# Will this change to a Trainium2 kernel pass its check?

The kernel runs 3 model parts in a row (tinystar, lstm, stablelm) on the 8 cores of one Trainium2 chip. It is written with Tile and Bass and kept as a source tree under src/, which a build step joins into one file. The check builds it, runs it in the instruction-level simulator with the race detector on, and compares the outputs with a reference. The source before the change passes.

## The change

~~~diff
--- a/src/duet.py
+++ b/src/duet.py
@@ -64,13 +64,13 @@
         low, high = (0, 1), (2, 3)
         return (
             (self.second_drive, self.pump(3), self.drive(1, low), self.turn(4)),
-            (self.drive(1, high), self.own_inputs, self.columns, self.pump(3), self.drive(2, low), self.turn(2), self.decode.prepare),
-            (self.product(0), self.drive(2, (2,)), self.first_rows, self.drive(2, (3,)), self.turned_rows(0), self.turn(4)),
+            (self.drive(1, high), self.own_inputs, self.columns, self.pump(4), self.drive(2, low), self.turn(2), self.decode.prepare),
+            (self.product(0), self.drive(2, (2,)), self.first_rows, self.pump(1), self.drive(2, (3,)), self.turned_rows(0), self.turn(4)),
             (self.pump(3), self.drive(3, low + high), self.turn(2)),
             (self.own_columns, self.pump(4), self.qkv(0), self.qkv(1), self.rotate),
-            (self.pump(3), self.queries, self.product(1), self.scores(0), self.turned_rows(1), self.rows(0)),
+            (self.pump(4), self.queries, self.product(1), self.scores(0), self.turned_rows(1), self.rows(0)),
             (self.pump(4), self.product(2), self.scores(1), self.scores(2), self.rows(1), self.weigh(0), self.weigh(1), self.rows(2), self.spread(0), self.spread(1)),
-            (self.pump(4), self.scores(3), self.rows(3), self.weigh(2), self.weigh(3), self.qkv(2), self.mixed(0), self.mixed(1), self.spread(2),
+            (self.scores(3), self.rows(3), self.weigh(2), self.weigh(3), self.qkv(2), self.mixed(0), self.mixed(1), self.spread(2),
              self.taken(0), self.finished(0), self.spread(3), self.mixed(2), self.mixed(3)),
         )
     def sends(self):
--- a/src/schedule.py
+++ b/src/schedule.py
@@ -33,7 +33,7 @@
         for load in loads:
             load.over(slots[slot])
     return [*first, *second[:3], w_back, w_in, h0a, h0b, b_in, w_own, *second[3:], c0, b_row, *keys[:12], *w_q, *keys[12:], *w_k,
-            *values[:8], *w_v, *values[8:], *w_o]
+            *values[:8], *w_v, *values[8:12], *w_o, *values[12:]]
 def run(tc, ins, outs):
     nc = tc.nc
     arena, lanes = Arena(nc), Lanes(tc, DMAS)
--- a/src/tinystar/layers.py
+++ b/src/tinystar/layers.py
@@ -14,5 +14,5 @@
         if l == 0:
             ffn.run(lanes, arena, c, p, l, stream, exchange, (1, 1, 0))
         else:
-            ffn.run(lanes, arena, c, p, l, stream, exchange, (2, 2, 0), y, tail, lambda s: keys.turn(s, 14))
+            ffn.run(lanes, arena, c, p, l, stream, exchange, (2, 3, 0), y, tail, lambda s: keys.turn(s, 14))
 
~~~

## Review

The change moves pump counts in src/duet.py, reorders loads in src/schedule.py and alters a tuple in src/tinystar/layers.py. How does src/schedule.py place the load slots, and in which order are the loads issued?

~~~text
$ cat -n src/schedule.py | sed -n '1,52p'
1	from src.common.arena import Arena
2	from src.common.consts import Consts
3	from src.common.exchange import Exchange
4	from src.common.order import Lanes
5	from src.common.stream import RING, Stream, split
6	from src.duet import Duet
7	from src.outputs import Outputs
8	from src.lstm import load as lstm_load
9	from src.lstm import start as lstm_start
10	from src.lstm.config import STEPS
11	from src.lstm.plan import Plan as LstmPlan
12	from src.stablelm import load as stablelm_load
13	from src.stablelm.keys import Keys
14	from src.stablelm.plan import Plan as StablelmPlan
15	from src.tinystar import layers as tinystar
16	from src.tinystar import load as tinystar_load
17	from src.tinystar.plan import Plan as TinystarPlan
18	SENDS = 2 + 2 * 2 + 2 + STEPS + 1 + 1 + STEPS // 2 + 2 + 2
19	DMAS = RING + 5
20	def all_loads(ins, c, ts, ls, sl):
21	    first, second = tinystar_load.loads(ins, ts, 0), tinystar_load.loads(ins, ts, 1)
22	    keys = stablelm_load.cache(sl.raw, ins["stablelm_k_past"], lambda out, src: split(out, src, 4))
23	    values = stablelm_load.cache(sl.values, ins["stablelm_v_past"], lambda out, src: split(out, src, 4))
24	    w_q, w_k, w_v, w_o = stablelm_load.weights(ins, sl)
25	    slots = ts.slots.tensors
26	    for i, load in enumerate(values[12:]):
27	        load.over(sl.keys[i])
28	    for i, slot in ((0, 5), (2, 2), (4, 3), (6, 4)):
29	        for load in values[i:i + 2]:
30	            load.over(slots[slot])
31	    w_back, w_in, h0a, h0b, c0, b_row, b_in, w_own = lstm_load.loads(ins, c, ls)
32	    for slot, loads in ((0, w_q), (1, w_k), (6, (c0, *w_v))):
33	        for load in loads:
34	            load.over(slots[slot])
35	    return [*first, *second[:3], w_back, w_in, h0a, h0b, b_in, w_own, *second[3:], c0, b_row, *keys[:12], *w_q, *keys[12:], *w_k,
36	            *values[:8], *w_v, *values[8:], *w_o]
37	def run(tc, ins, outs):
38	    nc = tc.nc
39	    arena, lanes = Arena(nc), Lanes(tc, DMAS)
40	    ts, ls, sl = TinystarPlan(arena), LstmPlan(arena), StablelmPlan(arena)
41	    stream = Stream(lanes)
42	    def first(s, c):
43	        tinystar_load.first(s, ins, c, ts, lanes.dma())
44	    c = Consts(lanes, arena, first, (*ts.rows, ls.b_in, sl.bias))
45	    outputs = Outputs(nc, outs, c.pid)
46	    stream.add(all_loads(ins, c, ts, ls, sl))
47	    keys, vectors = Keys(sl), [lanes.dma() for _ in range(2)]
48	    buffers = [*(t[:] for t in (*ts.kvall, *ts.htx, ts.partx, *ls.xt, *ls.state, sl.x, *sl.mixall, *sl.y2all)), *outputs.buffers()]
49	    with Exchange(tc, SENDS, buffers) as exchange:
50	        hand_over = lambda s, ready: lstm_start.turned(s, arena, c, ls, ready)
51	        tinystar.run(lanes, arena, c, ts, stream, exchange, ins, vectors, ls.y0, hand_over, keys)
52	        Duet(lanes, arena, c, ls, sl, keys, stream, exchange, ins, vectors[0]).run(outputs)
~~~

What does pump in src/duet.py do with its count, and which steps of the two models follow each pump in the phase lists?

~~~text
$ cat -n src/duet.py | sed -n '1,80p'
1	from src.common import norm
2	from src.common.order import Section
3	from src.common.types import Act
4	from src.common.warm import warm
5	from src.lstm import cell, project, start, steps
6	from src.stablelm import attend, heads, load, output
7	class Duet:
8	    def __init__(self, lanes, arena, c, ls, sl, keys, stream, exchange, ins, vectors):
9	        self.lanes, self.arena, self.c, self.ls, self.sl, self.stream, self.exchange = lanes, arena, c, ls, sl, stream, exchange
10	        self.keys, self.decode = keys, attend.Decode(lanes.nc, arena, c, sl)
11	        self.own, self.vectors, self.ins = lanes.dma(), vectors, ins
12	    def turn(self, n):
13	        return lambda s: self.keys.turn(s, n)
14	    def pump(self, n):
15	        return lambda s: self.stream.pump(s, n)
16	    def drive(self, i, quarters, step=(0, 1)):
17	        return lambda s: cell.drive(s, self.arena, self.c, self.ls, i, quarters, step)
18	    def second_drive(self, s):
19	        self.drive(0, range(4), (1,))(s)
20	    def columns(self, s):
21	        load.columns(s, self.arena, self.c, self.sl, 4)
22	    def warm(self, n):
23	        def piece(s):
24	            warm(s, self.arena, 5, self.c.ident[:], self.ls.w_back[:, 0, :], n)
25	            s.done(s.pe, self.c.ident)
26	        return piece
27	    def own_inputs(self, s):
28	        project.own_columns(s, self.c, self.ls, s.dve)
29	    def product(self, i):
30	        return lambda s: project.product(s, self.arena, self.c, self.ls, i, 7)
31	    def turned_rows(self, i):
32	        return lambda s: project.turned(s, self.arena, self.c, self.ls, i, 7)
33	    def first_rows(self, s):
34	        project.first_rows(s, self.arena, self.c, self.ls, 6)
35	    def statistics(self, s):
36	        heads.statistics(s, self.sl)
37	    def own_columns(self, s):
38	        load.own_input(s, self.c, self.sl, self.own)
39	    def qkv(self, part):
40	        return lambda s: heads.project(s, self.arena, self.c, self.sl, part)
41	    def rotate(self, s):
42	        heads.rotate(s, self.sl)
43	    def queries(self, s):
44	        heads.spread(s, self.arena, self.c, self.sl, self.decode)
45	    def scores(self, g):
46	        return lambda s: self.decode.scores(s, g)
47	    def rows(self, *groups):
48	        return lambda s: self.decode.rows(s, *groups)
49	    def weigh(self, g):
50	        return lambda s: self.decode.weigh(s, g)
51	    def spread(self, g):
52	        return lambda s: self.decode.spread(s, g)
53	    def mixed(self, g):
54	        return lambda s: self.decode.mix(s, g)
55	    def taken(self, half):
56	        def piece(s):
57	            self.decode.take(s, 2 * half)
58	            self.decode.take(s, 2 * half + 1)
59	            self.decode.new_weights(s, half)
60	        return piece
61	    def finished(self, half):
62	        return lambda s: self.decode.finish(s, half)
63	    def pieces(self):
64	        low, high = (0, 1), (2, 3)
65	        return (
66	            (self.second_drive, self.pump(3), self.drive(1, low), self.turn(4)),
67	            (self.drive(1, high), self.own_inputs, self.columns, self.pump(3), self.drive(2, low), self.turn(2), self.decode.prepare),
68	            (self.product(0), self.drive(2, (2,)), self.first_rows, self.drive(2, (3,)), self.turned_rows(0), self.turn(4)),
69	            (self.pump(3), self.drive(3, low + high), self.turn(2)),
70	            (self.own_columns, self.pump(4), self.qkv(0), self.qkv(1), self.rotate),
71	            (self.pump(3), self.queries, self.product(1), self.scores(0), self.turned_rows(1), self.rows(0)),
72	            (self.pump(4), self.product(2), self.scores(1), self.scores(2), self.rows(1), self.weigh(0), self.weigh(1), self.rows(2), self.spread(0), self.spread(1)),
73	            (self.pump(4), self.scores(3), self.rows(3), self.weigh(2), self.weigh(3), self.qkv(2), self.mixed(0), self.mixed(1), self.spread(2),
74	             self.taken(0), self.finished(0), self.spread(3), self.mixed(2), self.mixed(3)),
75	        )
76	    def sends(self):
77	        ls, sl, gather = self.ls, self.sl, self.exchange.gather
78	        rows = lambda i: lambda: self.exchange.to_first(self.outputs.rows(ls, i))
79	        tokens, store = lambda: self.outputs.tokens(self.exchange, ls), self.outputs
80	        return ((), (), (lambda: gather(sl.x[:], ls.first[:]),), (), (rows(0),), (), (rows(1), lambda: store.store_rows(0)), (tokens,))
~~~

In src/duet.py the pumps of lines 66 to 73 sum 3+3+3+4+3+4+4=24 before, and 3+4+1+3+4+4+4=23 after; src/schedule.py lines 26 to 34 lay values and weights over slots and keys. What does Stream.pump issue for each count, and what does the ring limit?

~~~text
$ cat -n src/common/stream.py | sed -n '1,45p'
1	RING = 10
2	RUN, LONG = 512, 1536
3	def split(out, in_, n):
4	    return [(out[:, i:i + n], in_[:, i:i + n]) for i in range(0, out.shape[1], n)]
5	class Load:
6	    def __init__(self, tensor, *copies, run=None):
7	        self.tensor, self.copies, self.names, self.run = tensor, copies, [tensor.name], run
8	    def over(self, *tensors):
9	        self.names += [t.name for t in tensors]
10	        return self
11	class Slots:
12	    def __init__(self, tensors):
13	        self.tensors, self.put, self.got = tensors, 0, 0
14	    def free(self, s, *tensors):
15	        s.hand(s.pe, *tensors)
16	        for t in tensors:
17	            s.give(t.name, s.pe)
18	    def load(self, view, run=RUN):
19	        self.put += 1
20	        t = self.tensors[(self.put - 1) % len(self.tensors)]
21	        return Load(t, *split(t[:], view, 1 if run == RUN else 2), run=run)
22	    def halves(self, low, high, run=RUN):
23	        load, n = self.load(low), 1 if run == RUN else 2
24	        half = load.tensor.shape[0] // 2
25	        return Load(load.tensor, *split(load.tensor[0:half], low, n), *split(load.tensor[half:], high, n), run=run)
26	    def take(self):
27	        self.got += 1
28	        return self.tensors[(self.got - 1) % len(self.tensors)]
29	class Stream:
30	    def __init__(self, lanes):
31	        self.lanes = lanes
32	        self.rings = [lanes.dma() for i in range(RING)]
33	        self.loads, self.sent = [], 0
34	    def add(self, loads):
35	        self.loads += loads
36	    def pump(self, s, n=1):
37	        for load in self.loads[self.sent:self.sent + n]:
38	            lane = self.rings[self.sent % RING]
39	            s.sp.wait(lane, lane.n)
40	            s.claim(s.sp, *load.names)
41	            for out, in_ in load.copies:
42	                s.load(lane, out, in_, run=load.run)
43	            s.hand(lane, load.tensor)
44	            s.arrivals.setdefault(load.tensor.name, []).append((lane, lane.n))
45	            self.sent += 1
~~~

The previous lines in src/schedule.py and src/duet.py did not show how waits are produced; Section is imported from src/common/order.py. How do Lanes and Section order reads and writes, and what does done record?

~~~text
$ cat -n src/common/order.py | sed -n '1,76p'
1	class Lane:
2	    def __init__(self, engine, sem):
3	        self.engine, self.sem, self.n, self.seen = engine, sem, 0, {}
4	    def mark(self, inst, by=1):
5	        inst.then_inc(self.sem, by)
6	        self.n += by
7	        return self.n
8	    def wait(self, other, n):
9	        if n > self.seen.get(other, 0):
10	            self.engine.wait_ge(other.sem, n)
11	            self.seen[other] = n
12	    def wait_self(self):
13	        self.wait(self, self.n)
14	class Lanes:
15	    def __init__(self, tc, dmas):
16	        nc = tc.nc
17	        self.tc, self.nc = tc, nc
18	        self.spare = [tc.alloc_semaphore(f"dma{i}") for i in range(dmas)]
19	        self.pe = Lane(nc.tensor, tc.alloc_semaphore("lane_pe"))
20	        self.act = Lane(nc.scalar, tc.alloc_semaphore("lane_act"))
21	        self.dve = Lane(nc.vector, tc.alloc_semaphore("lane_dve"))
22	        self.pool = Lane(nc.gpsimd, tc.alloc_semaphore("lane_pool"))
23	        self.sp = Lane(nc.sync, None)
24	        self.dmas = []
25	    def dma(self):
26	        lane = Lane(None, self.spare.pop(0))
27	        self.dmas.append(lane)
28	        return lane
29	class Section:
30	    def __init__(self, lanes, name):
31	        self.lanes, self.name, self.keys, self.credits, self.arrivals = lanes, name, {}, {}, {}
32	        self.ends, self.hands, self.banks = {}, [], {}
33	        self.pe, self.act, self.dve, self.pool, self.sp = lanes.pe, lanes.act, lanes.dve, lanes.pool, lanes.sp
34	    def _all(self):
35	        return [self.pe, self.act, self.dve, self.pool, self.sp, *self.lanes.dmas]
36	    def __enter__(self):
37	        for lane in self._all():
38	            lane.n, lane.seen = 0, {}
39	        self.guard = self.lanes.tc.tile_critical(name=self.name, done=self.keys)
40	        self.guard.__enter__()
41	        return self
42	    def done(self, lane, *tensors):
43	        self.banks.update({(lane, t.name): (lane.n, t) for t in tensors if t.name.startswith("banks")})
44	        self.ends.setdefault(lane, {}).update((t.name, t) for t in tensors if not t.name.startswith("banks"))
45	    def hand(self, lane, *tensors, skip=0):
46	        self.hands.append((lane, lane.n + skip, tensors))
47	    def alone(self, c, lane, *tensors):
48	        self.hand(lane, *tensors)
49	        lane.mark(lane.engine.copy(c.spark[:], c.minus_half[:]) if lane is self.act else lane.engine.engine_nop())
50	    def early(self, lane, *tensors):
51	        lane.engine.clobber_nop([lane.engine.lower_ap(t[:]) for t in tensors])
52	    def give(self, what, lane, n=None):
53	        self.credits.setdefault(what, []).append((lane, lane.n if n is None else n))
54	    def claim(self, lane, *what):
55	        for one in what:
56	            for other, n in self.credits.pop(one, ()):
57	                lane.wait(other, n)
58	    def arrived(self, lane, tensor):
59	        for dma, n in self.arrivals.get(tensor.name, ()):
60	            lane.wait(dma, n)
61	    def load(self, lane, out, in_, *tensors, engine=None, run=None):
62	        cap = {"max_dma_last_dim": run} if run else {}
63	        n = lane.mark((engine or self.lanes.nc.sync).dma_start(out=out, in_=in_, **cap), 16)
64	        if tensors:
65	            self.done(lane, *tensors)
66	        return n
67	    def __exit__(self, *args):
68	        if args[0] is None:
69	            for (lane, _), (n, bank) in self.banks.items():
70	                self.keys.setdefault((lane.sem, n), []).append(bank[:])
71	            for lane, n, tensors in self.hands:
72	                self.keys.setdefault((lane.sem, min(n, lane.n)), []).extend(t[:] for t in tensors)
73	            for lane in self._all():
74	                if lane.n:
75	                    self.keys.setdefault((lane.sem, lane.n), []).extend(t[:] for t in self.ends.get(lane, {}).values())
76	        return self.guard.__exit__(*args)
~~~

The src/schedule.py lines name stablelm_load.cache and weights without their bodies. Which tensors do keys, values, w_q, w_k, w_v and w_o fill, and how many loads does each list hold?

~~~text
$ cat -n src/stablelm/load.py | sed -n '1,42p'
1	import concourse.bass as bass
2	from src.common.stream import Load, split
3	from src.common.types import P, Alu
4	from src.stablelm.config import CHUNK, E, GROUPS, KT, OWN, PER
5	def small(s, ins, p, lane):
6	    act = s.lanes.nc.scalar
7	    for n, name in enumerate(("stablelm_g_a", "stablelm_b_a")):
8	        s.load(lane, p.rows[n * KT:(n + 1) * KT, :], ins[name].rearrange("(r p) -> r p", p=P), engine=act)
9	    for n, name in enumerate(("stablelm_b_q", "stablelm_b_k", "stablelm_b_v")):
10	        s.load(lane, p.bias[0:1, n * OWN:(n + 1) * OWN], ins[name].rearrange("(o n) -> o n", o=1), engine=act)
11	    for n, name in enumerate(("stablelm_cos", "stablelm_cos", "stablelm_sin", "stablelm_sin")):
12	        s.load(lane, p.cs16[:, n, :], ins[name][0:1, :].partition_broadcast(P).rearrange("p o n -> p (o n)"), engine=act)
13	    s.done(lane, p.rows, p.bias, p.cs16)
14	def columns(s, arena, c, p, bank):
15	    nc, n = s.lanes.nc, 2 * KT
16	    ps = arena.bank16(bank)[:, 0:n]
17	    k = s.pe.mark(nc.tensor.transpose(ps, p.rows[:], c.ident[0:n, 0:n]))
18	    s.dve.mark(nc.vector.tensor_copy(p.cs[:], p.cs16[:]))
19	    for h in range(2):
20	        rows = slice(h * E, (h + 1) * E)
21	        s.dve.mark(nc.vector.tensor_copy(p.stack[rows, :], c.ident[rows, rows]))
22	    s.dve.mark(nc.vector.memset(p.quarter[:], 0.0))
23	    s.dve.wait_self()
24	    s.dve.mark(nc.vector.tensor_scalar(p.cs[:, 2, :], p.cs[:, 2, :], -1.0, None, Alu.mult))
25	    for g in range(GROUPS):
26	        rows = slice(g * PER, (g + 1) * PER)
27	        s.dve.mark(nc.vector.tensor_copy(p.place[rows, :], c.ident[rows, rows]))
28	        s.dve.mark(nc.vector.memset(p.quarter[rows, g:g + 1], 1.0))
29	    s.dve.wait(s.pe, k)
30	    s.dve.mark(nc.vector.tensor_copy(p.vec[:], ps))
31	    s.done(s.pe, p.rows, arena.pairs[bank // 2])
32	    s.done(s.dve, p.vec, p.cs, p.cs16, p.stack, p.place, p.quarter, c.ident, arena.pairs[bank // 2])
33	def cache(tensors, src, copies):
34	    view = lambda b: src[b:b + CHUNK].rearrange("b h (hi lo) e -> (h hi) b (lo e)", lo=4)
35	    return [Load(t, *copies(t[:], view(CHUNK * i))) for i, t in enumerate(tensors)]
36	def weights(ins, p):
37	    view = lambda name, ks: ins["stablelm_w_" + name].rearrange("(k p) n -> p k n", p=P)[:, ks]
38	    halves = (slice(0, KT // 2), slice(KT // 2, KT))
39	    return [[Load(t, *split(t[:, ks], view(name, ks), 4)) for ks in halves] for t, name in zip((*p.w, p.w_o), "qkvo")]
40	def own_input(s, c, p, lane):
41	    src = p.x[:].rearrange("b (q r) n -> b q (r n)", r=2)[:, bass.ds(c.pid % 4, 1), :]
42	    s.load(lane, p.xown[:], src.rearrange("b q n -> b (q n)"), p.xown, p.x)
~~~

src/stablelm/load.py lines 33 to 39 show one load per cache tensor and two per weight. The src/schedule.py lines call sl.raw, sl.values and sl.keys without sizes. How are these tensors placed in the arena by src/stablelm/plan.py, and does the plan itself overlay any of them?

~~~text
$ cat -n src/stablelm/plan.py | sed -n '1,55p'
1	from src.common.types import BF16, F32, P
2	from src.stablelm.config import BATCH, CHUNK, GROUPS, HALF, HEADS, KT, OWN, PER, ROT, RUN
3	KB = 1024
4	VALUES = (("ring", 45 * KB), ("ring", 18 * KB), ("ring", 27 * KB), ("ring", 36 * KB), ("raw", 0), ("ring", 0), ("keys", 0), ("keys", 8 * KB))
5	class Plan:
6	    def __init__(self, arena):
7	        const = arena.region("const", skip=14 * KB + 512)
8	        self.rows = const.take("sl_rows", [2 * KT, P], BF16)
9	        self.vec = const.take("sl_vec", [P, 2 * KT], F32)
10	        self.bias = const.take("sl_bias", [P, 3 * OWN], BF16)
11	        self.cs16 = const.take("sl_cs16", [P, 4, ROT], BF16)
12	        self.cs = const.take("sl_cs", [P, 4, ROT], F32)
13	        self.stack = const.take("sl_stack", [P, OWN // HEADS], BF16)
14	        self.place = const.take("sl_place", [P, PER], F32)
15	        self.quarter = const.take("sl_quarter", [P, GROUPS], F32)
16	        self.w = [arena.region("ring", skip=skip * KB).take(f"sl_w{n}", [P, KT, OWN], BF16) for n, skip in (("q", 0), ("k", 9), ("v", 54))]
17	        self.w_o = arena.region("ring", skip=9 * KB).take("sl_w_o", [P, KT, OWN], BF16)
18	        keys = arena.region("keys")
19	        self.keys = [keys.take(f"sl_k{i}", [P, CHUNK, P, 2], BF16) for i in range(BATCH // CHUNK)]
20	        keys = arena.region("keys", skip=P)
21	        self.raw = [keys.take(f"sl_raw{i}", [P, CHUNK, RUN], BF16) for i in range(BATCH // CHUNK)]
22	        places = [(name, skip + at) for name, skip in VALUES for at in (0, 4 * KB)]
23	        self.values = [arena.region(name, skip=skip).take(f"sl_v{i}", [P, CHUNK, RUN], BF16) for i, (name, skip) in enumerate(places)]
24	        early = arena.region("act")
25	        self.x = early.take("sl_x", [P, 8, P], BF16)
26	        self.xown = early.take("sl_xown", [P, OWN], BF16)
27	        self.st = early.take("sl_st", [P, 2, 6], F32)
28	        self.mv = early.take("sl_mv", [P, 2], F32)
29	        self.rstd = early.take("sl_rstd", [P, 1], F32)
30	        self.stat = early.take("sl_stat", [P, 8, GROUPS], F32)
31	        self.ht = arena.region("act", skip=26112).take("sl_ht", [P, KT, P], BF16)
32	        early = arena.region("act", skip=26112 + 4 * KB)
33	        self.qkv = early.take("sl_qkv", [P, 3 * OWN], F32)
34	        self.rot = early.take("sl_rot", [P, 2, 8 * 2 * ROT], F32)
35	        self.qd = early.take("sl_qd", [P, OWN], BF16)
36	        self.qx = early.take("sl_qx", [P, 2, HEADS, BATCH], BF16)
37	        assert early.at <= arena.region("act", skip=36 * KB).at
38	        late = arena.region("act", skip=8 * KB)
39	        self.y2all = [late.take(f"sl_y2all{i}", [P, 8, OWN], BF16) for i in range(2)]
40	        self.xn = arena.region("act", skip=43904).take("sl_xn", [P, HALF], BF16)
41	        dead = arena.region("const", skip=2 * KB)
42	        self.scores = dead.take("sl_scores", [P, GROUPS, P], F32)
43	        self.back = dead.take("sl_back", [P, GROUPS, P], BF16)
44	        self.weights = dead.take("sl_weights", [P, GROUPS, P], BF16)
45	        self.px = [dead.take(f"sl_px{g}", [P, 2, 8, PER], BF16) for g in range(GROUPS)]
46	        self.conv = dead.take("sl_conv", [P, 2, P], F32)
47	        assert dead.at <= arena.region("const", skip=11 * KB).at
48	        late = arena.region("act", skip=16 * KB)
49	        self.m1 = late.take("sl_m1", [P, HEADS, P], BF16)
50	        self.mix32 = late.take("sl_mix32", [P, OWN], F32)
51	        self.mixb = late.take("sl_mixb", [P, OWN], BF16)
52	        self.mixt = [late.take(f"sl_mixt{i}", [P, 2, P // 2], BF16) for i in range(2)]
53	        self.y2 = [late.take(f"sl_y2{i}", [P, OWN], BF16) for i in range(2)]
54	        late = arena.region("act", skip=3 * KB)
55	        self.mixall = [late.take(f"sl_mixall{i}", [P, 8, 2, P // 2], BF16) for i in range(2)]
~~~

src/common/order.py lines 53 to 57 show credits held per Section and claimed; src/stablelm/plan.py lines 16 and 17 put sl_wk and sl_w_o both at ring offset 9 KB. The scores, rows, weigh and spread pieces of src/duet.py lead into the Decode class of src/stablelm/attend.py. Which tensors do they read, and what do they give back?

~~~text
$ cat -n src/stablelm/attend.py | sed -n '1,80p'
1	from src.common import moves
2	from src.common.types import P, Act, Alu, Axis
3	from src.stablelm.config import CHUNK, E, HEADS, OWN, PARTS, PER, SCALE
4	from src.stablelm.heads import regroup
5	SCORES = MIX = (4, 5, 0, 1)
6	class Decode:
7	    def __init__(self, nc, arena, c, p):
8	        self.nc, self.arena, self.c, self.p = nc, arena, c, p
9	        self.counts = {}
10	    def note(self, s, lane, *key):
11	        self.counts.setdefault((s, *key), []).append((lane, lane.n))
12	    def follow(self, s, lane, *key):
13	        for other, n in self.counts.get((s, *key), ()):
14	            lane.wait(other, n)
15	    def prepare(self, s):
16	        for t in (self.p.qx, *self.p.px):
17	            s.dve.mark(self.nc.vector.memset(t[:], 0.0))
18	        s.done(s.dve, self.p.qx, *self.p.px)
19	    def scores(self, s, g):
20	        nc, p, bank = self.nc, self.p, SCORES[g]
21	        s.claim(s.pe, bank)
22	        ps = self.arena.bank(bank)[:, 0:P].rearrange("p (h b) -> p h b", b=PER)
23	        for keys in p.keys[PARTS * g:PARTS * (g + 1)]:
24	            s.claim(s.pe, ("turned", keys.name))
25	        self.follow(s, s.pe, "queries")
26	        for b in range(g * PER, (g + 1) * PER):
27	            keys = p.keys[b // CHUNK]
28	            for t in range(2):
29	                last = nc.tensor.matmul(ps[:, :, b % PER], lhsT=keys[:, b % CHUNK, :, t], rhs=p.qx[:, t, :, b], start=b % PER + t == 0,
30	                                        stop=b % PER + t == PER, skip_group_check=True)
31	        s.pe.mark(last)
32	        self.note(s, s.pe, "scored", g)
33	        for keys in p.keys[PARTS * g:PARTS * (g + 1)]:
34	            s.give(keys.name, s.pe)
35	        s.done(s.pe, p.qx, self.arena.pairs[bank // 2], *p.keys[PARTS * g:PARTS * (g + 1)])
36	    def turned_scores(self, g):
37	        return self.arena.bank(SCORES[g])[:, P:2 * P]
38	    def rows(self, s, *groups):
39	        p, counts = self.p, []
40	        for g in groups:
41	            self.follow(s, s.act, "scored", g)
42	            counts.append(moves.copy(s, s.act, p.scores[:, g, :], self.arena.bank(SCORES[g])[:, 0:P]))
43	            s.done(s.act, p.scores, self.arena.pairs[SCORES[g] // 2])
44	        for g, n in zip(groups, counts):
45	            s.pe.wait(s.act, n)
46	            s.pe.mark(self.nc.tensor.transpose(self.turned_scores(g), p.scores[:, g, :], self.c.ident32[:]))
47	            self.note(s, s.pe, "rows", g)
48	            s.done(s.pe, p.scores, self.arena.pairs[SCORES[g] // 2], self.c.ident32)
49	    def weigh(self, s, g):
50	        nc, p, pair = self.nc, self.p, self.arena.pairs[SCORES[g] // 2]
51	        col = lambda i: p.stat[:, i, g:g + 1]
52	        self.follow(s, s.dve, "rows", g)
53	        s.dve.mark(nc.vector.reduce_max(col(1), self.turned_scores(g), axis=Axis.X))
54	        s.dve.wait_self()
55	        n = s.dve.mark(nc.vector.tensor_scalar(col(1), col(1), col(0), -SCALE, Alu.max, Alu.mult))
56	        s.act.wait(s.dve, n)
57	        s.act.mark(nc.scalar.activation(p.weights[:, g, :], self.turned_scores(g), Act.Exp, bias=col(1), scale=SCALE, accum_out=col(3)))
58	        s.act.mark(nc.scalar.activation(col(2), col(0), Act.Exp, bias=col(1), scale=SCALE))
59	        s.give(SCORES[g], s.act)
60	        self.note(s, s.act, "weighed", g)
61	        s.done(s.dve, p.stat, pair)
62	        s.done(s.act, p.stat, p.weights, pair)
63	    def spread(self, s, g):
64	        nc, p = self.nc, self.p
65	        col = lambda i: p.stat[:, i, g:g + 1]
66	        self.follow(s, s.dve, "weighed", g)
67	        s.dve.mark(nc.vector.tensor_tensor(col(4), col(3), col(2), Alu.add))
68	        s.dve.wait_self()
69	        s.dve.mark(nc.vector.reciprocal(col(4), col(4)))
70	        s.dve.wait_self()
71	        s.dve.mark(nc.vector.tensor_scalar(p.weights[:, g, :], p.weights[:, g, :], col(4), None, Alu.mult))
72	        s.dve.mark(nc.vector.tensor_tensor(col(5), col(2), col(4), Alu.mult))
73	        s.dve.wait_self()
74	        s.dve.mark(nc.vector.transpose(p.back[:, g, :], p.weights[:, g, :]))
75	        s.dve.wait_self()
76	        src = p.back[:, g, :].rearrange("p (r s b) -> p r s b", r=2, s=2)
77	        out = p.px[g][:].rearrange("p r (h s) b -> p h r s b", s=2)
78	        s.act.wait(s.dve, s.dve.n)
79	        for h in range(HEADS):
80	            rows = slice(h * PER, (h + 1) * PER)
~~~

src/stablelm/attend.py lines 19 to 35 show scores giving the keys. The qkv pieces of src/duet.py lead into heads.project of src/stablelm/heads.py. Which weight does each part read, how does it wait for it, and is anything given back for the ring?

~~~text
$ cat -n src/stablelm/heads.py | sed -n '1,80p'
1	from src.common import moves, norm
2	from src.common.types import P, Alu, Axis
3	from src.stablelm.config import BATCH, E, EPS, GROUPS, HEADS, KT, OWN, PER, ROT
4	TURNED = (range(0, 5), range(5, 8))
5	def twice(h):
6	    return (*TURNED[h], *(8 + k for k in TURNED[h]))
7	def halves(p):
8	    x = p.x[:].rearrange("b r n -> b (r n)")
9	    return [x[:, h * 512:(h + 1) * 512] for h in range(2)]
10	def statistics(s, p):
11	    norm.stats(s, halves(p), p, EPS)
12	    s.hand(s.dve, p.x)
13	def turned(s, arena, c, p):
14	    ready = [norm.centre(s, p.xn[:, h * 512:(h + 1) * 512], x, p) for h, x in enumerate(halves(p))]
15	    s.done(s.dve, p.mv, p.rstd, p.xn, p.x)
16	    for h, lane in enumerate((s.dve, s.act)):
17	        n = norm.turn(s, c, 6 + h, arena.bank16(6 + h), [p.xn[:, k * P:(k + 1) * P] for k in TURNED[h]], max(ready))
18	        lane.wait(s.pe, n)
19	        scaled(s, lane, arena, p, h)
20	    s.done(s.pe, p.xn, c.ident, arena.pairs[3])
21	def scaled(s, lane, arena, p, h):
22	    ps = arena.bank16(6 + h)
23	    for k in twice(h):
24	        i = k % 8 - TURNED[h][0]
25	        norm.scale(s, lane, p.ht[:, k, :], ps[:, i * P:(i + 1) * P], p.vec[:, k:k + 1], p.vec[:, KT + k:KT + k + 1])
26	    s.give(6 + h, lane)
27	    s.give(("ht", h), lane)
28	    s.done(lane, p.ht, p.vec, arena.pairs[3])
29	def project(s, arena, c, p, n):
30	    nc = s.lanes.nc
31	    bank, cols = 6 + n % 2, slice(n * OWN, (n + 1) * OWN)
32	    s.claim(s.pe, bank)
33	    ps = arena.bank(bank)[:, 0:OWN]
34	    for h in range(2):
35	        s.claim(s.pe, ("ht", h))
36	        for k in twice(h):
37	            nc.tensor.matmul(ps, lhsT=p.ht[:, k, :], rhs=p.w[n][:, k, :], start=k == 0, stop=False)
38	    k = s.pe.mark(nc.tensor.matmul(ps, lhsT=c.ones[:, 0:P], rhs=p.bias[:, cols], start=False, stop=True))
39	    s.give(p.w[n].name, s.pe, k)
40	    lane = s.dve if n % 2 else s.act
41	    s.give(bank, lane, moves.copy_after(s, lane, p.qkv[:, cols], ps, (s.pe, k)))
42	    s.give("qkv", lane)
43	    s.hand(s.pe, p.ht)
44	    s.done(s.pe, p.w[n], p.bias, c.ones, arena.pairs[3])
45	    s.done(lane, p.qkv, arena.pairs[3])
46	def rotate(s, p):
47	    nc = s.lanes.nc
48	    x = p.qkv[:, 0:2 * OWN].rearrange("p (h t r) -> p h t r", h=2 * HEADS, r=ROT)[:, :, 0:2, :]
49	    a, b = (p.rot[:, i, :].rearrange("p (h t r) -> p h t r", t=2, r=ROT) for i in range(2))
50	    s.claim(s.dve, "qkv")
51	    s.dve.wait_self()
52	    s.dve.mark(nc.vector.tensor_tensor(a, x, p.cs[:, 0:2, :].unsqueeze(1).to_broadcast([P, 2 * HEADS, 2, ROT]), Alu.mult))
53	    for t in range(2):
54	        one = p.cs[:, 2 + t:3 + t, :].to_broadcast([P, 2 * HEADS, ROT])
55	        s.dve.mark(nc.vector.tensor_tensor(b[:, :, t, :], x[:, :, 1 - t, :], one, Alu.mult))
56	    s.dve.wait_self()
57	    n = s.dve.mark(nc.vector.tensor_tensor(x, a, b, Alu.add))
58	    s.dve.wait_self()
59	    q, k = p.qkv[:, 0:OWN], p.qkv[:, OWN:2 * OWN]
60	    s.dve.mark(nc.vector.tensor_tensor(k, q, k, Alu.mult))
61	    s.dve.wait_self()
62	    s.dve.mark(nc.vector.tensor_reduce(p.stat[:, 7, :], k.rearrange("p (h e) -> p h e", e=E), axis=Axis.X, op=Alu.add))
63	    moves.copy_after(s, s.act, p.qd[:], q, (s.dve, n))
64	    s.done(s.dve, p.qkv, p.rot, p.cs, p.stat)
65	    s.done(s.act, p.qkv, p.qd)
66	def regroup(s, p, ps, values, out, picks, rows=slice(0, P)):
67	    nc, n = s.lanes.nc, rows.stop - rows.start
68	    spread = p.conv[:, picks, 0:n].rearrange("p (c j) -> p c j", j=PER)
69	    cols = n // PER
70	    first = rows.start // PER
71	    wide = values[:, first:first + cols].unsqueeze(2).to_broadcast([P, cols, PER])
72	    k = s.dve.mark(nc.vector.tensor_tensor(spread, wide, p.place[:].unsqueeze(1).to_broadcast([P, cols, PER]), Alu.mult))
73	    s.pe.wait(s.dve, k)
74	    k = s.pe.mark(nc.tensor.matmul(ps[rows, 0:GROUPS], lhsT=p.conv[:, picks, 0:n], rhs=p.quarter[:], start=True, stop=True))
75	    k = moves.copy_after(s, s.dve, out[rows], ps[rows, 0:GROUPS], (s.pe, k))
76	    s.done(s.pe, p.conv, p.quarter)
77	    s.done(s.dve, p.conv, p.place, p.stat)
78	    return k
79	def spread(s, arena, c, p, decode):
80	    ps = arena.bank16(6)[:, 0:2 * P]
~~~

Overlap is by plan: sl_v8 and sl_v9 at raw 0 and 4 KB, sl_v10 and sl_v11 at ring 0 and 4 KB, sl_w_o over sl_wk, sl_wv at ring 54 KB beside c0. Where do the LSTM tensors lie, in raw and ring above all?

~~~text
$ cat -n src/lstm/plan.py | sed -n '1,36p'
1	from src.common.types import BF16, F32, P
2	from src.lstm.config import AHEAD, FT, HID, KT, PER, SEQS, STEPS
3	class Plan:
4	    def inputs(self, n, k):
5	        src = self.xt[0] if n == 0 else self.xt[1]
6	        return src[:].rearrange("p r (n f b) -> p n f r b", f=FT, b=PER)[:, max(n - 1, 0), k]
7	    def __init__(self, arena):
8	        early = arena.region("act", skip=3072)
9	        self.xt = [early.take(f"ls_xt{i}", [P, 8, n * FT * PER], BF16) for i, n in enumerate(AHEAD)]
10	        act = arena.region("act", skip=12 * 1024)
11	        self.state = [act.take(f"ls_state{i}", [P, 2, KT, SEQS], BF16) for i in range(4)]
12	        h0t = act.at
13	        self.h0t = act.take("ls_h0t", [P, KT, SEQS], BF16)
14	        self.xown = arena.place("ls_xown", [P, STEPS, SEQS], BF16, h0t)
15	        act = arena.region("act", skip=36 * 1024)
16	        self.send = [act.take(f"ls_send{i}", [P, SEQS], BF16) for i in range(2)]
17	        self.cell = [act.take(f"ls_cell{i}", [P, SEQS], F32) for i in range(2)]
18	        self.gate = act.take("ls_gate", [P, 4, SEQS], F32)
19	        self.prod = act.take("ls_prod", [P, 2, SEQS], F32)
20	        self.xsend = act.take("ls_xsend", [P, STEPS, FT, PER], BF16)
21	        self.yt = act.take("ls_yt", [P, 2, SEQS], BF16)
22	        self.y1 = [act.take(f"ls_y1{i}", [SEQS, 2, P], BF16) for i in range(4)]
23	        self.y0 = arena.region("act", skip=46080).take("y0", [P, FT * P], BF16)
24	        const = arena.region("const", skip=11 * 1024)
25	        self.w_own = const.take("ls_w_own", [P, KT, P], BF16)
26	        self.b_in = const.take("ls_b_in", [P, 4 * P], BF16)
27	        self.b_own = const.take("ls_b_own", [P, 1], F32)
28	        raw = arena.region("raw")
29	        self.w_in = raw.take("ls_w_in", [P, KT, 4 * P], BF16)
30	        self.w_back = raw.take("ls_w_back", [P, KT, 4 * P], BF16)
31	        keys = arena.region("keys", skip=60 * 1024 + P)
32	        self.h0 = [keys.take(f"ls_h0{i}", [SEQS, HID // 2], BF16) for i in range(2)]
33	        late = arena.region("ring", skip=62 * 1024)
34	        self.c0 = late.take("ls_c0", [SEQS, P], BF16)
35	        self.b_row = late.take("ls_b_row", [1, P], BF16)
36	        self.first = late.take("ls_first", [P, P], BF16)
~~~

ls_w_in lies at raw 0, ls_h0 at keys 60 KB+128; src/duet.py imports steps from src/lstm. In which Section do the pieces run, and what runs on sync or waits for sync in it?

~~~text
$ cat -n src/lstm/steps.py | sed -n '1,32p'
1	from src.common.order import Section
2	from src.common.warm import warm
3	from src.lstm import cell
4	def run(lanes, arena, c, p, n, exchange, pieces, after, ahead=(), power=None):
5	    i, t = divmod(n, 2)
6	    with Section(lanes, f"step{n}") as s:
7	        s.early(s.pe, arena.pairs[i % 2])
8	        if n == 0:
9	            state = p.h0t
10	            cell.back(s, arena, p, 0, 0, state)
11	            warm(s, arena, 4, c.ident[:], p.w_back[:, 0, :], 8)
12	            s.done(s.pe, c.ident)
13	            cell.drive(s, arena, c, p, 0, (0, 1, 2), (0,))
14	            most = s.pe.n
15	            cell.drive(s, arena, c, p, 0, (3,), (0,))
16	            ready = s.pe.n
17	            s.done(s.pe, state)
18	        else:
19	            state = p.state[(n - 1) // 2]
20	            most, ready = cell.back(s, arena, p, i, t, state[:, (n - 1) % 2])
21	            s.hand(s.pe, state)
22	        for piece in ahead:
23	            piece(s)
24	        cell.advance(s, arena, p, i, t, most, ready)
25	        s.sp.wait(s.dve, s.dve.n)
26	        for piece in pieces:
27	            piece(s)
28	    if power:
29	        power()
30	    exchange.gather(p.state[i][:, t], p.send[t][:])
31	    for piece in after:
32	        piece()
~~~

sl_v8 and sl_v9 move into step4 and lie over ls_w_in, so the reader of ls_w_in decides. Does cell.drive report ls_w_in as done, and does cell.back read the raw region?

~~~text
$ cat -n src/lstm/cell.py | sed -n '1,62p'
1	from src.common.types import P, Act, Alu
2	from src.lstm.config import CELL, FORGET, FT, IN, KT, OUT, SEQS
3	def gate(arena, i, t, q, n=1):
4	    bank = t if q < OUT else 1 - t
5	    return arena.bank(2 * (i % 2) + bank)[:, q * SEQS:(q + n) * SEQS]
6	def fold(s, p):
7	    both = p.w_in[:, 0:2, :]
8	    s.dve.mark(s.lanes.nc.vector.tensor_tensor(both, both, p.w_in[:, FT:KT, :], Alu.add))
9	    s.hand(s.dve, p.w_in)
10	def drive(s, arena, c, p, i, quarters, steps=(0, 1)):
11	    nc = s.lanes.nc
12	    s.claim(s.pe, ("gates", i % 2))
13	    opens = lambda q, t: i > 0 and (q == IN if len(steps) == 2 else t == 0 and q in (IN, OUT))
14	    for q in quarters:
15	        for t in steps:
16	            out = gate(arena, i, t, q)
17	            for k in range(FT):
18	                nc.tensor.matmul(out, lhsT=p.w_in[:, k, q * P:(q + 1) * P], rhs=p.inputs(2 * i + t, k), start=opens(q, t) and k == 0, stop=False,
19	                                 skip_group_check=True)
20	            last = nc.tensor.matmul(out, lhsT=p.b_in[:, q * P:(q + 1) * P], rhs=c.ones[:, 0:SEQS], start=False, stop=False, skip_group_check=True)
21	    s.pe.mark(last)
22	    s.done(s.pe, p.w_in, p.b_in, *(p.xt[min(2 * i + t, 1)] for t in steps), c.ones, arena.pairs[i % 2])
23	def back(s, arena, p, i, t, state):
24	    nc, counts = s.lanes.nc, []
25	    for q in range(4):
26	        for k in range(KT):
27	            last = nc.tensor.matmul(gate(arena, i, t, q), lhsT=p.w_back[:, k, q * P:(q + 1) * P], rhs=state[:, k, :],
28	                                    start=i + t == 0 and q in (IN, OUT) and k == 0, stop=k == KT - 1, skip_group_check=True)
29	            if q >= CELL and k == KT - 1:
30	                counts.append(s.pe.mark(last))
31	    s.done(s.pe, p.w_back, arena.pairs[i % 2])
32	    s.give(p.w_back.name, s.pe)
33	    return counts
34	def advance(s, arena, p, i, t, most, ready):
35	    nc = s.lanes.nc
36	    old, new = p.cell[t], p.cell[1 - t]
37	    flat = p.gate[:].rearrange("p q b -> p (q b)")
38	    s.act.wait(s.pe, most)
39	    half = s.act.mark(nc.scalar.activation(flat[:, 0:CELL * SEQS], gate(arena, i, t, IN, 2), Act.Tanh, scale=0.5))
40	    tan = s.act.mark(nc.scalar.activation(p.gate[:, CELL, :], gate(arena, i, t, CELL), Act.Tanh))
41	    s.dve.wait(s.act, half)
42	    s.dve.mark(nc.vector.scalar_tensor_tensor(p.prod[:, 1, :], p.gate[:, FORGET, :], 1.0, old[:], Alu.add, Alu.mult))
43	    s.dve.wait(s.act, tan)
44	    s.dve.mark(nc.vector.scalar_tensor_tensor(p.prod[:, 0, :], p.gate[:, IN, :], 1.0, p.gate[:, CELL, :], Alu.add, Alu.mult))
45	    s.dve.wait_self()
46	    n = s.dve.mark(nc.vector.tensor_tensor(p.prod[:, 1, :], p.prod[:, 0, :], p.prod[:, 1, :], Alu.add))
47	    s.act.wait(s.pe, ready)
48	    out = s.act.mark(nc.scalar.activation(p.gate[:, OUT, :], gate(arena, i, t, OUT), Act.Tanh, scale=0.5))
49	    s.give(("gates", i % 2), s.act, out)
50	    s.done(s.act, arena.pairs[i % 2])
51	    s.act.wait(s.dve, n)
52	    n = s.act.mark(nc.scalar.activation(p.prod[:, 0, :], p.prod[:, 1, :], Act.Tanh, scale=0.5))
53	    s.dve.wait_self()
54	    s.dve.mark(nc.vector.tensor_scalar(new[:], p.prod[:, 1, :], 0.5, None, Alu.mult))
55	    s.dve.wait(s.act, out)
56	    s.dve.mark(nc.vector.tensor_scalar(p.gate[:, OUT, :], p.gate[:, OUT, :], 0.5, 0.5, Alu.mult, Alu.add))
57	    s.dve.wait(s.act, n)
58	    s.dve.wait_self()
59	    s.hand(s.act, p.gate, p.prod)
60	    s.dve.mark(nc.vector.tensor_tensor(p.send[t][:], p.gate[:, OUT, :], p.prod[:, 0, :], Alu.mult))
61	    s.hand(s.dve, p.send[t])
62	    s.hand(s.dve, p.gate, p.prod, *p.cell, skip=1)
~~~

src/lstm/cell.py line 22 reports ls_w_in done, and drive(3) in step3 is its last listed reader. Does queries in step5, heads.spread, read sl_wq or sl_wk, which sl_v10, sl_v11 and sl_w_o now overwrite there?

~~~text
$ cat -n src/stablelm/heads.py | sed -n '79,91p'
79	def spread(s, arena, c, p, decode):
80	    ps = arena.bank16(6)[:, 0:2 * P]
81	    s.claim(s.pe, 6)
82	    n = moves.turn(s, c, ps, [p.qd[:, t::2] for t in range(2)])
83	    for h, lane in enumerate((s.dve, s.act, s.dve, s.act)):
84	        rows = slice(h * PER, (h + 1) * PER)
85	        src = ps[rows].rearrange("p (t b) -> p t b", b=BATCH)
86	        s.give(6, lane, moves.copy_after(s, lane, p.qx[rows, :, h, :], src, (s.pe, n)))
87	        decode.note(s, lane, "queries")
88	        s.done(lane, p.qx, arena.pairs[3])
89	    s.claim(s.pe, 7)
90	    s.give(7, s.dve, regroup(s, p, arena.bank(7), p.stat[:, 7, :], p.stat[:, 0, :], 0))
91	    s.done(s.pe, p.qd, c.ident, arena.pairs[3])
~~~

heads.spread lines 79 to 91 show no read of sl_wq or sl_wk, so the step5 overwrite has no reader beside it in those lines. Among the places still unread are src/stablelm/attend.py from line 81 on, with the mix that duet.py line 54 calls, and src/stablelm/output.py, likely the reader of sl_w_o.

## Verdict

1. The change moves one load into layer 1 of tinystar and the others between step0 and step6; w_o goes ahead of sl_v12 to sl_v15. Duet counts become 3+4+1+3+4+4+4=23 instead of 24, and layer 1 gains one, so the sum holds.
2. The guard is unchanged: claim covers releases within a Section; between Sections the order goes through done keys.
3. Layer 1 adds raw14, keys 56 KB+128 to 60 KB+128, ending where ls_h0 begins.
4. step4 loads sl_v8 and sl_v9 over ls_w_in. drive(3) reads it in step3 and reports it done (cell.py line 22). cell.back reads ls_w_back, from raw 8 KB.
5. step5, the heaviest risk, overwrites sl_wq and sl_wk. qkv(0) and qkv(1) read them in step4 and report done (heads.py line 44); heads.spread does not read them.
6. step6 overwrites keys 0 to 16 KB; scores(0) reported chunks 0 to 3 done in step5, while scores(1) and scores(2) read chunks 4 to 11.
7. qkv(2) reads an earlier Section's loads. Waits point backwards, so no cycle appears. src/stablelm/output.py was not read; its sl_w_o read likely follows in a later Section.

Forecast: passes.

## The check

~~~text
tile_stack_tinystar_lstm_stablelm.py: 35 modules, 1678 lines
Relative error of output 0 in the simulator: 4.565e-03
Relative error of output 1 in the simulator: 4.891e-03
Relative error of output 2 in the simulator: 5.973e-03
1 passed
~~~

## What the pass rests on

The changed kernel passed with relative errors of 4.565e-03, 4.891e-03 and 5.973e-03, as forecast, though a pass shows no cause. Step5 is where the overwrite of sl_wq begins, one Section after qkv(0). If sl_v10 and sl_v11 are sent within step4, does the check report an unordered access between their loads and the matmuls of qkv(0)?

Safety rests on the Section boundary between qkv(0) in step4 and the loads of sl_v10 and sl_v11 in step5. Both tensors share ring bytes with sl_wq. For sections with done=, Tile keeps in order, outside the bodies and at their edges, the accesses to tensors that alloc_sbuf_tensor_at laid on the same bytes under different names (self-built handles excepted); heads.py line 44 lists sl_wq for that. Between the instructions of one body Tile adds no waits, and claim looks up the name sl_v10, not sl_wq. With six loads in step4 and two in step5, the wait that the body puts ahead of the loads is the one on advance, while the matmuls of qkv(0) stay unordered against them, so a data race should be reported.

~~~diff
--- a/src/duet.py
+++ b/src/duet.py
@@ -67,8 +67,8 @@
             (self.drive(1, high), self.own_inputs, self.columns, self.pump(4), self.drive(2, low), self.turn(2), self.decode.prepare),
             (self.product(0), self.drive(2, (2,)), self.first_rows, self.pump(1), self.drive(2, (3,)), self.turned_rows(0), self.turn(4)),
             (self.pump(3), self.drive(3, low + high), self.turn(2)),
-            (self.own_columns, self.pump(4), self.qkv(0), self.qkv(1), self.rotate),
-            (self.pump(4), self.queries, self.product(1), self.scores(0), self.turned_rows(1), self.rows(0)),
+            (self.own_columns, self.pump(6), self.qkv(0), self.qkv(1), self.rotate),
+            (self.pump(2), self.queries, self.product(1), self.scores(0), self.turned_rows(1), self.rows(0)),
             (self.pump(4), self.product(2), self.scores(1), self.scores(2), self.rows(1), self.weigh(0), self.weigh(1), self.rows(2), self.spread(0), self.spread(1)),
             (self.scores(3), self.rows(3), self.weigh(2), self.weigh(3), self.qkv(2), self.mixed(0), self.mixed(1), self.spread(2),
              self.taken(0), self.finished(0), self.spread(3), self.mixed(2), self.mixed(3)),
~~~

Data race: the build likely succeeds, and the race detector should report RaceCondition between the load of sl_v10 or sl_v11 and a qkv(0) matmul reading sl_wq in step4.

~~~text
tile_stack_tinystar_lstm_stablelm.py: 35 modules, 1678 lines
E   concourse.bass_interp.WorkerRaceCondition: Worker process crashed during simulation: 1 (exit code 1), 2 (exit code 1), 3 (exit code 1), 4 (exit code 1), 5 (exit code 1), 6 (exit code 1), 7 (exit code 1), 8 (exit code 1)
E   Worker 1 raised bass_rust.RaceCondition: Single-core race (core 0)
E   WRITE(timed_kernel/sl_v10_228) without proper synchronization with prior op READ(timed_kernel/sl_wq_182) which is PE instruction #1379, but this WRITE is only synchronized with PE instructions through #1376. The current op is SDMA packets on HWDGE queue of SP (qSPDynamicHW) engines 0,1,2,3,4,5,6,7,8,9,10,11,12,13,14,15 (#167 on engine 0).
E   Prior Instruction I-3481 :  PE Matmult out=[dt.float32@banks67_set:[[1024, 128], [1, 256]]] in=[dt.bfloat16@timed_kernel/sl_wq_182_set+512:[[4096, 128], [1, 256]], dt.bfloat16@timed_kernel/sl_ht_240_set+256:[[2048, 128], [1, 128]]] start_tensor_calc=False stop_tensor_calc=False tile_size=(128, 128) tile_position=(0, 0)  layer=timed_kernel
E   Current Instruction I-3475 :  SP DMACopy wait:S[dma4]>=208 out=[dt.bfloat16@timed_kernel/sl_v10_228_set:[[2048, 128], [256, 4], [1, 256]]] in=[dt.bfloat16@stablelm_v_past_set+2621440:[[256, 128], [32768, 4], [1, 256]]] queue=qSPDynamicHW mode=Copy oob_is_err=True cce_op=AluOpType.bypass single_packet=False ant_dge_precooked=True  update:S[dma4]+=16 layer=timed_kernel
E   Prior READ AP: PhysicalAccessPattern(ap=[[4096, 128], [1, 256]], offset=512, dtype=dt.bfloat16, dynamic_ap_info=None, memref='timed_kernel/sl_wq_182', memsetref='timed_kernel/sl_wq_182_set', shape_register=None, bass_ap=None)
E   Current WRITE AP: PhysicalAccessPattern(ap=[[2048, 128], [256, 4], [1, 256]], offset=0, dtype=dt.bfloat16, dynamic_ap_info=None, memref='timed_kernel/sl_v10_228', memsetref='timed_kernel/sl_v10_228_set', shape_register=None, bass_ap=None)
E   Shadow view of prior READ:765
E   Shadow view of current WRITE:810
E   Prior Instruction Traceback:
E     File "test_sim_stack_tinystar_lstm_stablelm.py", line 1161, in test_tile_stack_tinystar_lstm_stablelm
E       _rtest()
E     File "test_sim_stack_tinystar_lstm_stablelm.py", line 867, in test_tile_stack_tinystar_lstm_stablelm
E       _ret = tile_stack_tinystar_lstm_stablelm_kernel(tc, ins, outs)
E     File "src/main.py:10, in tile_stack_tinystar_lstm_stablelm_kernel
E       schedule__run(tc, ins, outs)
E     File "src/schedule.py:52, in schedule__run
E       duet__Duet(lanes, arena, c, ls, sl, keys, stream, exchange, ins, vectors[0]).run(outputs)
E     File "src/duet.py:96, in run
E       lstm_steps__run(lanes, arena, c, ls, n, self.exchange, pieces, sends)
E     File "src/lstm/steps.py:27, in lstm_steps__run
E       piece(s)
E     File "src/duet.py:40, in <lambda>
E       return lambda s: stablelm_heads__project(s, self.arena, self.c, self.sl, part)
E     File "src/stablelm/heads.py:37, in stablelm_heads__project
E       nc.tensor.matmul(ps, lhsT=p.ht[:, k, :], rhs=p.w[n][:, k, :], start=k == 0, stop=False)
E   Current Instruction Traceback:
E     File "test_sim_stack_tinystar_lstm_stablelm.py", line 1161, in test_tile_stack_tinystar_lstm_stablelm
E       _rtest()
E     File "test_sim_stack_tinystar_lstm_stablelm.py", line 867, in test_tile_stack_tinystar_lstm_stablelm
E       _ret = tile_stack_tinystar_lstm_stablelm_kernel(tc, ins, outs)
E     File "src/main.py:10, in tile_stack_tinystar_lstm_stablelm_kernel
E       schedule__run(tc, ins, outs)
E     File "src/schedule.py:52, in schedule__run
E       duet__Duet(lanes, arena, c, ls, sl, keys, stream, exchange, ins, vectors[0]).run(outputs)
E     File "src/duet.py:96, in run
E       lstm_steps__run(lanes, arena, c, ls, n, self.exchange, pieces, sends)
E     File "src/lstm/steps.py:27, in lstm_steps__run
E       piece(s)
E     File "src/duet.py:15, in <lambda>
...
E     File "src/common/order.py:63, in load
E       n = lane.mark((engine or self.lanes.nc.sync).dma_start(out=out, in_=in_, **cap), 16)
E   caused by RuntimeError: in instruction I-3475: OpDebugInfo(OpDebugInfoData { op_name: None, tensorizer_id: None, filename: Some("tile_stack_tinystar_lstm_stablelm.py"), lineno: Some(112), bass_funcname: Some("common_order__Section.load"), kernel_name: Some("test_tile_stack_tinystar_lstm_stablelm:timed_kernel"), 
E   (The other workers' errors are in this exception's `raised`, and on stderr.)
1 failed
~~~

## Why

The changed kernel sends sl_v10 in step5, one Section after qkv(0) reads sl_wq in step4; src/stablelm/plan.py lays both from ring 0 on, and heads.py line 44 lists sl_wq as done on PE. For sections with true done= values, programming-models/02-tile.md says that Tile keeps in order, outside the bodies and at their edges, accesses to tensors that alloc_sbuf_tensor_at laid on the same bytes under different names (self-built handles excepted), and adds no waits between a body's instructions. With sl_v10 and sl_v11 moved into step4 ahead of qkv(0), the run raised RaceCondition: the sl_v10 write was synchronized with PE through #1376, the sl_wq read was #1379. The runs do not isolate the orders for sl_v11, sl_v8 or sl_w_o. In these runs, sl_v10 raced when sent ahead of qkv(0) in the same Section, and held when sent in a later one.

Read before the verdict: src/schedule.py:1-52, src/duet.py:1-80, src/common/stream.py:1-45, src/common/order.py:1-76, src/stablelm/load.py:1-42, src/stablelm/plan.py:1-55, src/stablelm/attend.py:1-80, src/stablelm/heads.py:1-80, src/lstm/plan.py:1-36, src/lstm/steps.py:1-32, src/lstm/cell.py:1-62, src/stablelm/heads.py:79-91.
